# Will this change to a Trainium2 kernel pass its check?

The kernel runs 3 model parts in a row (gemma1b, dsv2, olmo1) on the 8 cores of one Trainium2 chip. It is written with Tile and Bass and kept as a source tree under src/, which a build step joins into one file. The check builds it, runs it in the instruction-level simulator with the race detector on, and compares the outputs with a reference. The source before the change passes.

## The change

~~~diff
--- a/src/dsv2/inputs.py
+++ b/src/dsv2/inputs.py
@@ -15,18 +15,20 @@
 def load_tiles(k, name, k0, k1, after=()):
     out = {"w_q": "d_wq_raw", "w_lift": "d_lift", "w_o": "d_wo"}[name]
     k.m.setdefault(("loaded", out), []).append(k.stream.load(k.sb[out][:, k0:k1, :], tiles(k.ins[f"dsv2_{name}"], k0, k1), after))
-def load_up(k, name, *starts, after=()):
+def load_up(k, name, *starts, after=(), ahead=None):
     for k0 in starts:
         out = k.sb[f"d_{name}"][:, FF * k0 : FF * (k0 + 4)].rearrange("p (c m n) -> p c m n", m=2, n=FF)
-        k.m.setdefault(f"d_{name}", []).append(k.stream.load(out, row_pairs(k.ins[f"dsv2_w_{name}"], k0 // 2, k0 // 2 + 2), after))
+        src, step = row_pairs(k.ins[f"dsv2_w_{name}"], k0 // 2, k0 // 2 + 2), 1 if ahead else 2
+        pairs = [(out[:, c : c + step], src[:, c : c + step]) for c in range(0, 2, step)]
+        k.m.setdefault(f"d_{name}", []).append(k.stream.pieces(pairs, after, ahead=ahead))
 def zero_down(k):
     for rows in (slice(32, 64), slice(64, 128)):
         k.pool.wait(k.pool.last)
         k.m["d_down zeros"] = k.pool.done(k.nc.gpsimd.memset(k.sb["d_down"][rows, 5, :], 0.0))
-def load_down(k, after):
+def load_down(k, after=()):
     for j in range(6):
         rows = 128 if j < 5 else HIDDEN[5][1]
         src = k.ins["dsv2_w_down"][128 * j : 128 * j + rows, :]
         ready = [after, k.m["folded"], k.m["d_down zeros"], k.m["d_prob", 1, 1] if j == 4 else None]
-        k.m.setdefault("d_down", []).append(k.stream.load(k.sb["d_down"][0:rows, j, :], src, ready, run=1024))
+        k.m.setdefault(("d_down", j // 3), []).append(k.stream.load(k.sb["d_down"][0:rows, j, :], src, ready, run=1024, ahead=3))
 
--- a/src/dsv2/mlp.py
+++ b/src/dsv2/mlp.py
@@ -38,9 +38,9 @@
 def down(k, g, n, bank, parts=(0, 1)):
     sb, (i, quad) = k.sb, divmod(n, 2)
     y = k.banks.acc(bank, 128, 512).rearrange("p (s c) -> p s c", s=4)
-    k.pe.wait(k.m["d_down"], k.banks.free[bank] if parts[0] == 0 else None)
+    k.pe.wait(k.banks.free[bank] if parts[0] == 0 else None)
     for part in parts:
-        k.pe.wait(k.m["d_hid", g, part])
+        k.pe.wait(k.m["d_down", part], k.m["d_hid", g, part])
         for j in range(3 * part, 3 * part + 3):
             w = sb["d_down"][:, j, :].rearrange("p (s i c) -> p i s c", s=8, i=2)[:, i, 4 * quad : 4 * quad + 4, :]
             t = mm(k, y, sb[f"d_hid{g}"][:, j, :], w, j == 0, j == 5, mark=j == 3 * part + 2)
--- a/src/dsv2/plan.py
+++ b/src/dsv2/plan.py
@@ -29,6 +29,6 @@
     row("D", 1024, ("d_a", [128, FF + PAD], BF))
     row("D", 3584, ("y1_tok", [128, 2, 256], BF), *((f"d_hid{g}", [128, 6, EACH], BF) for g in range(GROUPS)), ("x2b", [128, 2, 256], BF))
     row("D", 7680, ("y1f", [48, 256], BF))
-    for name, place_ in (("src0", 12800), ("src1", 17408), ("dst0", 8704), ("dst1", 32768)):
+    for name, place_ in (("src0", 27136), ("src1", 17408), ("dst0", 8704), ("dst1", 32768)):
         row("D", place_, (f"d_y_{name}", [128, 8, 2, EACH], BF))
 
--- a/src/olmo1/plan.py
+++ b/src/olmo1/plan.py
@@ -9,10 +9,10 @@
     row("D", 36864, ("o_v1", [128, 16, 128], BF))
     row("D", 21504, ("o_v2", [128, 16, 128], BF))
     row("D", 50368, ("o_wo", [128, 16, 256], BF))
-    at = row("D", 27168, ("o_e", [96, 128], F32), ("o_qk", [128, 4, 48], BF),
+    at = row("D", 13312, ("o_e", [96, 128], F32), ("o_qk", [128, 4, 48], BF),
              ("o_vT", [128, 96], F32), ("o_q", [128, 96], BF), ("o_qxk", [128, 96], F32))
-    assert at <= 31232
+    assert at <= 15360
     row("D", 8704, ("o_pb", [96, 1024], BF), ("o_pT", [128, 8, 96], BF))
-    row("D", 25632, ("o_cg", [128, 16, 48], BF))
+    row("D", 15360, ("o_cg", [128, 16, 48], BF))
     row("D", 31232, ("o_s", [128, 96], F32))
 
--- a/src/phases/dsv2.py
+++ b/src/phases/dsv2.py
@@ -11,11 +11,10 @@
     if sent == "kvT":
         inputs.load_tiles(k, "w_o", 0, 16, k.m["kvT", 0].ready)
         inputs.load_up(k, "gate", 8, 12)
-    elif sent == "d_mix":
-        inputs.load_up(k, "up", 0, after=[k.m["d_mix", 0].read, k.m["w parts", 1].read])
+        inputs.load_up(k, "up", 0, 4, after=k.m["w parts", 1].read, ahead=2)
     else:
-        inputs.load_up(k, "up", 4, 8, 12, after=k.m["xg", 0].read)
-        inputs.load_down(k, k.m["d_mix", 1].read)
+        inputs.load_up(k, "up", 8, 12, after=k.m["xg", 0].read)
+        inputs.load_down(k)
 def projections(k, g, banks):
     project.rotary(k, g, banks[0])
     for part, bank in zip((2, 0), banks[1:]):
@@ -58,7 +57,6 @@
     project.query(k, 1, 1, banks[3])
     for h in (0, 1):
         attend.mix(k, 0, h, h)
-    stream_behind(k, "d_mix")
     take_projections(k, 1, banks, (7, 2))
     for g in (0, 1):
         finish.spread_rows(k, g)
@@ -86,10 +84,9 @@
         attend.turn_probs(k, 1, h, bank)
     for h, bank in ((0, 6), (1, 7)):
         attend.mix(k, 1, h, bank)
-    stream_behind(k, "mixes")
+    stream_behind(k, "xg")
     act_tables.use(k, "exp tanh")
     g_mlp.down_part(k, 2, 1, 1, True)
-    out.seed(k, 1, 4)
     g_mlp.down_part(k, 2, 2, 5, False)
     finish.turn_all_rows(k, 0, (6, 7))
     finish.turn_all_rows(k, 1, (6, 7))
--- a/src/phases/last.py
+++ b/src/phases/last.py
@@ -10,17 +10,14 @@
     mlp.up(k, 0, 0, 1)
     mlp.hidden(k, 0, 0)
     for n in range(3):
-        inputs.load_keys(k, n, k.m["up done", 2])
+        inputs.load_keys(k, n, k.m["up done", 2], 5)
+    project.prepare(k)
     mlp.up(k, 0, 1, 0)
     mlp.turn_hidden(k, 0, 0, True)
-    out.w_o(k, 1, 4)
-    out.take(k, 1, 4)
-    mlp.up(k, 0, 1, 1, 0, 4)
-    out.send(k, 1, 4, 5)
-    mlp.up(k, 0, 1, 1, 4)
+    mlp.up(k, 0, 1, 1)
     mlp.hidden(k, 0, 1)
-    stream_for_olmo1(k)
     banks = (6, 7, 4, 5)
+    out.seed(k, 1, 0)
     for n in (0, 1):
         mlp.down(k, 0, n, banks[n], (0,))
     mlp.turn_hidden(k, 0, 1, False)
@@ -29,60 +26,65 @@
     for n in range(4):
         mlp.down(k, 0, n, banks[n], (1,))
     mlp.send_first(k)
-    finish.start(k, 2, 6)
-    finish.late_scale(k, 7)
+    out.w_o(k, 1, 0)
+    stream_for_olmo1(k)
+    out.take(k, 1, 0)
+    turn_keys(k, (6,), 0, on_act=True)
+    out.send(k, 1, 0, 3)
 def stream_for_olmo1(k):
     for i in range(3):
-        inputs.load_projection(k, i, [k.m["rows", "y0_0"], k.m["rows", "y0_1"], k.m["down 1", 2], k.m["seeded", 1]])
+        inputs.load_projection(k, i, [k.m["rows", "y0_0"], k.m["rows", "y0_1"], k.m["down 1", 2], k.m["seeded", 1]], 5)
     for part in (0, 1):
-        inputs.load_values(k, part, [k.m["query", 1, 1], k.m["kn", 1, 1], k.m["d_v", 1]])
+        inputs.load_values(k, part, [k.m["query", 1, 1], k.m["kn", 1, 1], k.m["d_v", 1]], 5)
     for part in (2, 3):
-        inputs.load_values(k, part, k.m["d_out", 1])
+        inputs.load_values(k, part, k.m["d_out", 1], 5)
 def second_group(k):
-    project.prepare(k)
+    finish.start(k, 2, 1)
+    turn_keys(k, (7, 4, 5), 1, 2, 3)
+    finish.late_scale(k, 2)
+    turn_keys(k, (6, 7, 4), 4, 5, 6)
+    finish.late_end(k, 2)
+    mlp.first_rows(k, 5, 6)
+    project.send(k)
+    turn_keys(k, (7, 4, 5, 6, 7), 7, 8, 9, 10, 11)
     out.scales(k, 1)
+    finish.turn_rows(k, 2, (4, 5))
+    for part in (4, 5):
+        inputs.load_values(k, part, [k.m["y0 read"], k.m["y", 2].read], 5)
     mlp.up(k, 1, 0, 0)
-    finish.late_end(k, 5)
-    finish.turn_rows(k, 2, (6, 7))
-    for part in (4, 5):
-        inputs.load_values(k, part, [k.m["y0 read"], k.m["y", 2].read])
     mlp.up(k, 1, 0, 1)
     mlp.hidden(k, 1, 0)
-    mlp.first_rows(k, 7, 6)
-    project.send(k)
+    mlp.rows(k, 0, 6)
+def olmo1(k):
+    project.center(k, 4)
     mlp.up(k, 1, 1, 0)
+    project.token_scales(k, 4)
     mlp.turn_hidden(k, 1, 0, True)
+    project.project(k, 5)
+    project.spread_scales(k, 4)
     mlp.up(k, 1, 1, 1)
     mlp.hidden(k, 1, 1)
     inputs.load_wo(k, [k.m["d_up", 1, 1, 1], k.m["d_mix", 1].read])
-    turn_keys(k, (4, 5), 0, 1)
-    mlp.turn_hidden(k, 1, 1, True)
-    turn_keys(k, (6, 7, 4, 5), 2, 3, 4, 5, 6, 7, 8)
-    mlp.rows(k, 0, 6)
-def olmo1(k):
-    project.center(k, 4)
-    turn_keys(k, (7, 5), 9, 10, on_act=True)
-    project.token_scales(k, 4)
-    mlp.down(k, 1, 0, 0)
-    project.project(k, 5)
-    project.spread_scales(k, 4)
-    mlp.down(k, 1, 1, 1)
     project.rotate(k, 4, 5)
-    turn_keys(k, (7,), 11)
-    mlp.down(k, 1, 2, 2)
+    mlp.down(k, 1, 0, 6, (0,))
+    mlp.down(k, 1, 1, 7, (0,))
     for name in ("y0_0", "y0_1", "y0_2"):
         k.finished.output(k.sp, name)
     attend.scores(k, 0, 96, 4)
-    attend.turn_scores(k, 4, 5, 6)
-    attend.softmax(k, 5, 6)
-    mlp.down(k, 1, 3, 3)
-    attend.turn_probs(k, (5, 7), 6)
+    mlp.turn_hidden(k, 1, 1, True)
+    attend.turn_scores(k, 4, 5, 2)
+    attend.softmax(k, 5, 2)
+    for n, bank in ((0, 6), (1, 7)):
+        mlp.down(k, 1, n, bank, (1,))
+    attend.turn_probs(k, (5, 3), 2)
+    mlp.down(k, 1, 2, 6)
     attend.mix(k, 0, 4)
     attend.mix(k, 1, 4)
-    mlp.rows(k, 1, 6, (0,))
-    warm(k, 3, 4)
+    mlp.down(k, 1, 3, 7)
+    mlp.rows(k, 1, 0, (0,))
+    warm(k, 3, 1)
     o_out.w_o(k, 4)
-    mlp.rows(k, 1, 7, (1,))
+    mlp.rows(k, 1, 0, (1,))
 def dsv2_mlp_and_olmo1(k):
     first_group(k)
     second_group(k)
~~~

## Review

The diff moves d_y_src0 in src/dsv2/plan.py from offset 12800 to 27136 and moves the o_e row and o_cg in the other plan. This look, from that hunk, asks which tiles of region D are placed around 12800, 13312, 15360 and 27136 in the dsv2 plan.

~~~text
$ cat -n src/dsv2/plan.py | sed -n '1,40p'
1	from src.common.kit import BF, F32
2	from src.dsv2.config import EACH, FF, GROUPS, PAD
3	def place(k):
4	    row = k.sb.row
5	    row("C", 0, ("pair_gains", [9, 256], BF))
6	    row("C", 0, ("d_wq", [128, 9, 384], BF), ("d_wkv", [128, 9, 192], BF), ("d_lift", [128, 4, 512], BF), ("d_wo", [128, 16, 256], BF),
7	        ("d_down", [128, 6, 2048], BF))
8	    at = row("C", 24704, ("d_wq_raw", [128, 16, 384], BF), ("d_wkv_raw", [128, 16, 192], BF))
9	    assert at <= k.sb.at["d_down"] + 5 * 4096
10	    row("A", 0, ("d_gate", [128, 16 * FF], BF), ("d_up", [128, 16 * FF], BF))
11	    at = row("D", 43712, *((f"yr{h}", [128, 8, 11, 16], BF) for h in (0, 1)),
12	             *((f"kvT{h}", [128, 512], BF) for h in (0, 1)), *((f"kv_src{h}", [128, 64], BF) for h in (0, 1)),
13	             *((f"k_raw{h}", [128, 128], BF) for h in (0, 1)))
14	    at = row("D", at, ("qn", [128, 2, 256], BF), ("q_raw", [128, 256], BF), ("q_rot", [128, 256], BF), ("d_t1", [128, 128], F32),
15	        ("d_t2", [128, 128], F32), ("d_cosT", [128, 256], BF), ("d_sinT", [128, 256], BF), ("d_mix_src", [128, 2, 128], BF),
16	        ("k_rot", [128, 256], BF), ("kn", [128, 2, 256], BF), ("fold", [128, 384], F32))
17	    assert k.sb.at["fold"] == 58304 and at <= 60096
18	    row("D", 56768, ("fold2", [128, 384], F32))
19	    row("D", 60096, ("x2", [128, 2, 256], F32))
20	    row("D", 0, ("lat_sq0", [128, 4, 128], BF), ("lat_r0", [128, 128], F32), ("d_prob0", [128, 2, 128], F32), ("d_probn0", [128, 2, 128], BF),
21	        ("d_probT0", [128, 2, 128], BF), ("d_v", [128, 2, 256], BF), ("d_mix0", [128, 8, 2, 128], BF))
22	    row("D", 8704, ("lat_sq1", [128, 4, 128], BF), ("lat_r1", [128, 128], F32), ("d_probn1", [128, 2, 256], BF), ("d_probT1", [128, 2, 256], BF))
23	    row("D", 13312, ("d_mix1", [128, 8, 2, 128], BF))
24	    row("D", 49344, ("xg1", [128, 8, 258], BF))
25	    row("C", 41088, ("d_prob1", [128, 2, 256], F32))
26	    row("D", 27136, ("xg0", [128, 8, 258], BF), ("xg_src", [128, 2, 258], BF))
27	    row("D", 2560, ("x2_sq", [128, 2, 256], BF))
28	    row("D", 42176, ("d_th", [128, 384], F32))
29	    row("D", 1024, ("d_a", [128, FF + PAD], BF))
30	    row("D", 3584, ("y1_tok", [128, 2, 256], BF), *((f"d_hid{g}", [128, 6, EACH], BF) for g in range(GROUPS)), ("x2b", [128, 2, 256], BF))
31	    row("D", 7680, ("y1f", [48, 256], BF))
32	    for name, place_ in (("src0", 12800), ("src1", 17408), ("dst0", 8704), ("dst1", 32768)):
33	        row("D", place_, (f"d_y_{name}", [128, 8, 2, EACH], BF))
~~~

Old src0 at 12800 reaches into d_mix1 at 13312, which 8 by 2 by 128 values of 2 bytes end at 17408; new src0 at 27136 shares its start with xg0. The size of src0 needs EACH, not shown. This look, from the olmo1 plan hunk, asks which OLMo tiles share the new places of o_e, o_cg and src0.

~~~text
$ cat -n src/olmo1/plan.py | sed -n '1,30p'
1	from src.common.kit import BF, F32
2	def place(k):
3	    row = k.sb.row
4	    row("B", 0, ("o_kT", [128, 96, 128], BF), ("o_w", [128, 3, 16, 256], BF))
5	    at = row("C", 0, ("o_v0", [128, 64, 128], BF), ("o_c", [128, 16, 48], BF), ("o_sq", [128, 16, 48], BF), ("o_mix", [128, 8, 2, 48], BF))
6	    assert at <= 22656
7	    row("A", 44160, ("y1T", [128, 8, 2, 48], BF))
8	    row("D", 46016, ("y1_first", [128, 2, 48], BF))
9	    row("D", 36864, ("o_v1", [128, 16, 128], BF))
10	    row("D", 21504, ("o_v2", [128, 16, 128], BF))
11	    row("D", 50368, ("o_wo", [128, 16, 256], BF))
12	    at = row("D", 27168, ("o_e", [96, 128], F32), ("o_qk", [128, 4, 48], BF),
13	             ("o_vT", [128, 96], F32), ("o_q", [128, 96], BF), ("o_qxk", [128, 96], F32))
14	    assert at <= 31232
15	    row("D", 8704, ("o_pb", [96, 1024], BF), ("o_pT", [128, 8, 96], BF))
16	    row("D", 25632, ("o_cg", [128, 16, 48], BF))
17	    row("D", 31232, ("o_s", [128, 96], F32))
~~~

The dsv2 plan left EACH open, and the down hunk now waits for ("d_down", part) after the bank wait. This look, from that hunk, asks how down, first_rows, send_first and the hidden tiles wait, and what they write into d_y_src0.

~~~text
$ cat -n src/dsv2/mlp.py | sed -n '1,80p'
1	import concourse.bass as bass
2	from src.common.kit import ACT, ALU
3	from src.common.ops import act_copy, activate, copy, mm, stt, tt, turn
4	from src.dsv2.config import FF, PAD, PARTS
5	BANKS = ((0, 2), (1, 3))
6	FIRST = 48
7	def pad_hidden(k):
8	    k.pool.wait(k.m["d_prob", 0, 0], k.m["d_prob", 0, 1])
9	    k.m["d_zeros"] = k.pool.done(k.nc.gpsimd.memset(k.sb["d_a"][:, FF : FF + PAD], 0.0))
10	def up(k, g, part, which, k0=0, k1=16):
11	    sb, w, bank, (h0, n) = k.sb, ("d_gate", "d_up")[which], BANKS[part][which], PARTS[part]
12	    k.pe.wait(k.m[w][0], k.m["xg", g], k.banks.free[bank] if k0 == 0 else None)
13	    for kt in range(k0, k1):
14	        k.pe.wait(k.m[w][kt // 4])
15	        t = mm(k, k.banks.acc(bank, 128, n), sb[f"xg{g}"][:, kt // 2, 128 * (kt % 2) : 128 * (kt % 2) + 128],
16	               sb[w][:, FF * kt + h0 : FF * kt + h0 + n], kt == 0, kt == 15, mark=kt == k1 - 1)
17	    k.m["d_up", g, part, which] = t
18	def hidden(k, g, part):
19	    sb, (gate, up_), (h0, n) = k.sb, BANKS[part], PARTS[part]
20	    a, th = sb["d_a"][:, h0 : h0 + n], sb["d_th"][:, 0:n]
21	    k.act.wait(k.m["d_up", g, part, 0], k.m["x2_half", g], k.m.get("d_th free"))
22	    t = activate(k, th, k.banks.acc(gate, 128, n), ACT.Tanh, scale=sb[f"x2_half{g}"][:])
23	    k.dve.wait(t, k.m["turned", 0, part] if g else None)
24	    s = k.banks.free[gate] = k.m["d_th free"] = stt(k.dve, a, th, 1.0, k.banks.acc(gate, 128, n), ALU.add, ALU.mult)
25	    k.dve.wait(s, k.m["d_up", g, part, 1], k.m["x2_square", g])
26	    k.m["d_hid rows", g, part] = k.banks.free[up_] = stt(k.dve, a, k.banks.acc(up_, 128, n), sb[f"x2_square{g}"][:], a, ALU.mult, ALU.mult)
27	def turn_hidden(k, g, part, on_act):
28	    sb, bank = k.sb, BANKS[part][0]
29	    k.pe.wait(k.m["d_hid rows", g, part], k.m["d_zeros"], k.banks.free[bank])
30	    for j in range(3):
31	        at = 128 * (3 * part + j)
32	        t = turn(k, k.banks.turn(bank, 128, 128, 128 * j), sb["d_a"][:, at : at + 128], k.c["ident"], mark=j == 2)
33	    k.m["turned", g, part] = t
34	    out, src = sb[f"d_hid{g}"][:, 3 * part : 3 * part + 3, :], k.banks.turn(bank, 128, 384).rearrange("p (j t) -> p j t", j=3)
35	    lane = k.act if on_act else k.dve
36	    lane.wait(t)
37	    k.m["d_hid", g, part] = k.banks.free[bank] = act_copy(k, out, src) if on_act else copy(k.dve, out, src)
38	def down(k, g, n, bank, parts=(0, 1)):
39	    sb, (i, quad) = k.sb, divmod(n, 2)
40	    y = k.banks.acc(bank, 128, 512).rearrange("p (s c) -> p s c", s=4)
41	    k.pe.wait(k.m["d_down"], k.banks.free[bank] if parts[0] == 0 else None)
42	    for part in parts:
43	        k.pe.wait(k.m["d_hid", g, part])
44	        for j in range(3 * part, 3 * part + 3):
45	            w = sb["d_down"][:, j, :].rearrange("p (s i c) -> p i s c", s=8, i=2)[:, i, 4 * quad : 4 * quad + 4, :]
46	            t = mm(k, y, sb[f"d_hid{g}"][:, j, :], w, j == 0, j == 5, mark=j == 3 * part + 2)
47	    if parts[-1] == 0:
48	        return
49	    src, dst = sb[f"d_y_src{g}"], sb[f"d_y_dst{g}"]
50	    lane, out = (k.dve, k.act)[n % 2], src[:, 4 * quad : 4 * quad + 4, i, :]
51	    lane.wait(t)
52	    e = k.banks.free[bank] = act_copy(k, out, y) if n % 2 else copy(k.dve, out, y)
53	    k.m["d_y part", g, n] = e
54	    if g and quad:
55	        after = [k.m["d_y part", g, n - 1], e, k.m["y1T"]]
56	        k.m["d_y", g, i] = [k.exchange.scatter(dst[:, :, i, :], src[:, :, i, :], "R p S c -> S p R c", after=after)]
57	def send_first(k):
58	    src, dst, word = k.sb["d_y_src0"], k.sb["d_y_dst0"], "R p S i c -> S p R i c"
59	    after = [*(k.m["d_y part", 0, n] for n in range(4)), k.m["d_mix", 1]]
60	    sends = [k.exchange.scatter(dst[rows], src[rows], word, after=after) for rows in (slice(0, FIRST), slice(FIRST, 128))]
61	    k.m["d_y first"], k.m["d_y", 0, 0], k.m["d_y", 0, 1] = sends[0], sends, sends
62	def _sums(k, g, bank, tokens, tiles):
63	    count = tiles[-1] + 1 - tiles[0]
64	    y = k.banks.acc(bank, tokens, 128 * count)
65	    for r in range(8):
66	        t = mm(k, y, k.c["ident"][0:tokens, 0:tokens], k.sb[f"d_y_dst{g}"][0:tokens, r, tiles[0] : tiles[-1] + 1, :], r == 0, r == 7, mark=r == 7)
67	    return y, t
68	def first_rows(k, bank, turn_bank):
69	    sb = k.sb
70	    k.pe.wait(k.m["d_y first"], k.banks.free[bank])
71	    y, t = _sums(k, 0, bank, FIRST, (0, 1))
72	    k.dve.wait(t, k.m["x2", 0])
73	    a = k.banks.free[bank] = tt(k.dve, sb["y1f"][:], y, sb["x2"][0:FIRST, 0, :], ALU.add)
74	    k.pe.wait(a, k.banks.free[turn_bank])
75	    for m in (0, 1):
76	        t = turn(k, k.banks.turn(turn_bank, 128, FIRST, FIRST * m), sb["y1f"][:, bass.ds(m, 128, step=2)], k.c["ident"][0:FIRST, 0:FIRST], mark=m == 1)
77	    k.dve.wait(t)
78	    k.m["y1 first"] = k.banks.free[turn_bank] = copy(k.dve, sb["y1_first"][:], k.banks.turn(turn_bank, 128, 2 * FIRST).rearrange("p (m t) -> p m t", m=2))
79	def rows(k, g, bank, tiles=(0, 1)):
80	    sb, cols = k.sb, slice(128 * tiles[0], 128 * tiles[-1] + 128)
~~~

The inputs hunk calls k.stream.pieces with an ahead value, and the phase hunk passes 5 to load_keys and others. This look, from the changed phase file, asks for the order of calls around second_group and olmo1 before the change, with turn_keys and its arguments.

~~~text
$ cat -n src/phases/last.py | sed -n '1,80p'
1	from src.common.warm import warm
2	from src.dsv2 import mlp, out
3	from src.gemma1b import finish
4	from src.olmo1 import attend, inputs, project
5	from src.olmo1 import out as o_out
6	from src.phases.keys import turn_keys
7	def first_group(k):
8	    out.scales(k, 0)
9	    mlp.up(k, 0, 0, 0)
10	    mlp.up(k, 0, 0, 1)
11	    mlp.hidden(k, 0, 0)
12	    for n in range(3):
13	        inputs.load_keys(k, n, k.m["up done", 2])
14	    mlp.up(k, 0, 1, 0)
15	    mlp.turn_hidden(k, 0, 0, True)
16	    out.w_o(k, 1, 4)
17	    out.take(k, 1, 4)
18	    mlp.up(k, 0, 1, 1, 0, 4)
19	    out.send(k, 1, 4, 5)
20	    mlp.up(k, 0, 1, 1, 4)
21	    mlp.hidden(k, 0, 1)
22	    stream_for_olmo1(k)
23	    banks = (6, 7, 4, 5)
24	    for n in (0, 1):
25	        mlp.down(k, 0, n, banks[n], (0,))
26	    mlp.turn_hidden(k, 0, 1, False)
27	    for n in (2, 3):
28	        mlp.down(k, 0, n, banks[n], (0,))
29	    for n in range(4):
30	        mlp.down(k, 0, n, banks[n], (1,))
31	    mlp.send_first(k)
32	    finish.start(k, 2, 6)
33	    finish.late_scale(k, 7)
34	def stream_for_olmo1(k):
35	    for i in range(3):
36	        inputs.load_projection(k, i, [k.m["rows", "y0_0"], k.m["rows", "y0_1"], k.m["down 1", 2], k.m["seeded", 1]])
37	    for part in (0, 1):
38	        inputs.load_values(k, part, [k.m["query", 1, 1], k.m["kn", 1, 1], k.m["d_v", 1]])
39	    for part in (2, 3):
40	        inputs.load_values(k, part, k.m["d_out", 1])
41	def second_group(k):
42	    project.prepare(k)
43	    out.scales(k, 1)
44	    mlp.up(k, 1, 0, 0)
45	    finish.late_end(k, 5)
46	    finish.turn_rows(k, 2, (6, 7))
47	    for part in (4, 5):
48	        inputs.load_values(k, part, [k.m["y0 read"], k.m["y", 2].read])
49	    mlp.up(k, 1, 0, 1)
50	    mlp.hidden(k, 1, 0)
51	    mlp.first_rows(k, 7, 6)
52	    project.send(k)
53	    mlp.up(k, 1, 1, 0)
54	    mlp.turn_hidden(k, 1, 0, True)
55	    mlp.up(k, 1, 1, 1)
56	    mlp.hidden(k, 1, 1)
57	    inputs.load_wo(k, [k.m["d_up", 1, 1, 1], k.m["d_mix", 1].read])
58	    turn_keys(k, (4, 5), 0, 1)
59	    mlp.turn_hidden(k, 1, 1, True)
60	    turn_keys(k, (6, 7, 4, 5), 2, 3, 4, 5, 6, 7, 8)
61	    mlp.rows(k, 0, 6)
62	def olmo1(k):
63	    project.center(k, 4)
64	    turn_keys(k, (7, 5), 9, 10, on_act=True)
65	    project.token_scales(k, 4)
66	    mlp.down(k, 1, 0, 0)
67	    project.project(k, 5)
68	    project.spread_scales(k, 4)
69	    mlp.down(k, 1, 1, 1)
70	    project.rotate(k, 4, 5)
71	    turn_keys(k, (7,), 11)
72	    mlp.down(k, 1, 2, 2)
73	    for name in ("y0_0", "y0_1", "y0_2"):
74	        k.finished.output(k.sp, name)
75	    attend.scores(k, 0, 96, 4)
76	    attend.turn_scores(k, 4, 5, 6)
77	    attend.softmax(k, 5, 6)
78	    mlp.down(k, 1, 3, 3)
79	    attend.turn_probs(k, (5, 7), 6)
80	    attend.mix(k, 0, 4)
~~~

The listings and the diff show that send_first waits for the four d_y parts, that down waits for its bank to be free where it starts with part 0, and that prepare now runs before out.w_o of group 1, whose mix tile holds the new o_cg place. This look, from the moved project.prepare call, asks which tiles prepare, send, center and project write, and behind which waits.

~~~text
$ cat -n src/olmo1/project.py | sed -n '1,80p'
1	from src.common.kit import ALU, BF, F32, X
2	from src.common.norms import column_sums, over_tiles, over_tokens, pooled_end, pooled_start, squares
3	from src.common.ops import copy, mm, stt, ts, tt
4	def prepare(k):
5	    sb, dve = k.sb, k.dve
6	    temp = sb.tiny("o_rot_t", [128, 128], F32)
7	    dve.wait(k.m["tables"], k.m["gains"])
8	    a = ts(dve, temp[:], k.c["ident"], k.g["cos"], ALU.mult)
9	    dve.wait(a)
10	    k.m["o_rot"] = stt(dve, sb.tiny("o_rot", [128, 128], BF)[:], k.c["swap128"], k.g["sin"], temp[:], ALU.mult, ALU.add)
11	    mask = sb.tiny("o_mask", [96, 8], F32)
12	    by_slot = k.c["ident"][0:96, 0:96].rearrange("p (h m j) -> p j h m", h=2, j=4)
13	    k.m["o_mask"] = dve.done(k.nc.vector.tensor_reduce(out=mask[:].rearrange("p (j h) -> p j h", h=2), in_=by_slot, axis=X, op=ALU.add))
14	    k.pool.wait(k.pool.last)
15	    k.m["ones_f"] = k.pool.done(k.nc.gpsimd.memset(sb.tiny("ones_f", [128, 1], F32)[:], 1.0))
16	def send(k):
17	    k.m["y1T"] = k.exchange.gather(k.sb["y1T"][:].rearrange("p r m t -> p r (m t)"), k.sb["y1_first"][:].rearrange("p m t -> p (m t)"), "R p f -> S p R f",
18	                                     after=[k.m["y1 first"]])
19	def center(k, bank):
20	    sb, y = k.sb, k.sb["y1T"][:].rearrange("p r m t -> p (r m) t")
21	    mean, t = column_sums(k, bank, [y[:, j, :] for j in range(16)], sb["over2048"][:], [k.m["y1T"], k.m["over2048"]])
22	    k.dve.wait(k.m["y1T"], t)
23	    k.m["o_cg"], k.m["o_sq"] = [], []
24	    for i in (slice(0, 8), slice(8, 16)):
25	        c = k.banks.free[bank] = tt(k.dve, sb["o_c"][:, i, :], y[:, i, :], over_tiles(mean, 8), ALU.subtract)
26	        k.dve.wait(c)
27	        k.m["o_cg"].append(tt(k.dve, sb["o_cg"][:, i, :], sb["o_c"][:, i, :], over_tokens(k.g["o_a"][:, i], 48), ALU.mult))
28	        k.m["o_sq"].append(squares(k, sb["o_c"][:, i, :], c, sb["o_sq"][:, i, :]))
29	def project(k, bank):
30	    out = k.banks.acc(bank, 128, 288).rearrange("p (t b) -> p t b", t=6)
31	    k.pe.wait(k.banks.free[bank], k.m["eps"])
32	    mm(k, k.banks.acc(bank, 128, 288), k.sb["ones"][:], k.sb["zero"][:].to_broadcast([128, 288]), True, False)
33	    for piece in (0, 1):
34	        k.pe.wait(k.m["o_cg"][piece], [k.m["o_w", i][2 * piece : 2 * piece + 2] for i in range(3)])
35	        for part in range(6):
36	            for j in range(8 * piece, 8 * piece + 8):
37	                t = mm(k, out[:, part, :], k.sb["o_w"][:, part // 2, j, 128 * (part % 2) : 128 * (part % 2) + 128], k.sb["o_cg"][:, j, :],
38	                       False, part == 5 and j == 15, mark=j == 15)
39	    k.m["o_qkv"] = t
40	def token_scales(k, bank):
41	    k.m["o_total"] = pooled_start(k, k.sb["o_sq"][:], k.m["o_sq"], k.sb.tiny("o_total", [48, 1], F32)[:], 2048, bank)
42	def spread_scales(k, bank):
43	    scale, t = pooled_end(k, k.sb["o_total"][:], k.m["o_total"], bank)
44	    k.dve.wait(t)
45	    k.m["o_scale"] = k.banks.free[bank] = copy(k.dve, k.sb.tiny("o_scale", [128, 48], F32)[:], scale)
46	def rotate(k, bank, qkv_bank):
47	    sb, dve = k.sb, k.dve
48	    qkv = k.banks.acc(qkv_bank, 128, 288).rearrange("p (t b) -> p t b", t=6)
49	    dve.wait(k.m["o_qkv"], k.m["o_scale"])
50	    a = tt(dve, sb["o_qk"][:], qkv[:, 0:4, :], over_tiles(sb["o_scale"][:], 4), ALU.mult)
51	    k.m["o_vT"] = k.banks.free[qkv_bank] = tt(dve, sb["o_vT"][:].rearrange("p (h b) -> p h b", h=2), qkv[:, 4:6, :], over_tiles(sb["o_scale"][:], 2), ALU.mult)
52	    k.pe.wait(a, k.m["o_rot"], k.banks.free[bank])
53	    rot = k.banks.acc(bank, 128, 192)
54	    t = mm(k, rot, sb["o_rot"][:], sb["o_qk"][:].rearrange("p a b -> p (a b)"), True, True, mark=True)
55	    dve.wait(t)
56	    k.m["o_q"] = copy(dve, sb["o_q"][:], rot[:, 0:96])
57	    dve.wait(k.m["o_q"])
58	    k.m["o_qxk"] = k.banks.free[bank] = tt(dve, sb["o_qxk"][:], sb["o_q"][:], rot[:, 96:192], ALU.mult)
~~~

The order of first_group is known from the diff: seed at bank 0, then w_o, take and send of group 1 with argument 3. This look, from those calls, asks which banks and tiles out.seed, out.w_o, out.take and out.send use.

~~~text
$ cat -n src/dsv2/out.py | sed -n '1,70p'
1	import concourse.bass as bass
2	from src.common.kit import ACT, ALU, F32, I32, X
3	from src.common.norms import over_tokens
4	from src.common.ops import activate, copy, mm, stt, ts, tt, turn
5	from src.dsv2.config import EPS, YT
6	def seed(k, g, bank):
7	    sb, x2 = k.sb, k.banks.acc(bank, 128, 256)
8	    k.pe.wait(k.m["y0 side", g], k.m["ones"], k.banks.free[bank])
9	    mm(k, x2, sb["ones"][:], sb["zero"][:].to_broadcast([128, 256]), True, False)
10	    for m in (0, 1):
11	        y = sb[f"y0_side{g}"][:, bass.ds((k.pe_pid * 2 + m) % YT, 1), :].rearrange("p o t -> p (o t)")
12	        k.m["seeded", g] = mm(k, x2[:, 128 * m : 128 * m + 128], y, k.c["ident"], False, False, mark=m == 1)
13	def w_o(k, g, bank):
14	    sb, x2 = k.sb, k.banks.acc(bank, 128, 256)
15	    k.pe.wait(k.m["d_mix", g], k.m["loaded", "d_wo"])
16	    for j in range(16):
17	        k.m["d_out", g] = mm(k, x2, sb[f"d_mix{g}"][:, j // 2, j % 2, :], sb["d_wo"][:, j, :], False, j == 15, mark=j == 15)
18	def take(k, g, bank):
19	    sb, dve, x2 = k.sb, k.dve, k.banks.acc(bank, 128, 256)
20	    dve.wait(k.m["d_out", g])
21	    a = k.m["x2b", g] = copy(dve, sb["x2b"][:, g, :], x2)
22	    k.act.wait(a)
23	    k.m["x2 sums", g] = activate(k, sb["x2_sq"][:, g, :], x2, ACT.Square, accum=sb["xg_src"].bitcast(F32)[:, g, 128:129])
24	def send(k, g, bank, turn_bank):
25	    sb, dve, turned = k.sb, k.dve, k.banks.turn(turn_bank, 128, 256)
26	    k.pe.wait(k.m["x2b", g], k.banks.free[turn_bank])
27	    for m in (0, 1):
28	        t = turn(k, turned[:, 128 * m : 128 * m + 128], sb["x2b"][:, g, bass.ds(m, 128, step=2)], k.c["ident"], mark=m == 1)
29	    dve.wait(t, k.m["gains"])
30	    by_tile = lambda a: a.rearrange("p (m t) -> p m t", m=2)
31	    a = k.banks.free[turn_bank] = tt(dve, by_tile(sb["xg_src"][:, g, 0:256]), by_tile(turned), over_tokens(k.g["d_m"], 128), ALU.mult)
32	    k.m["xg", g] = k.exchange.gather(sb[f"xg{g}"].bitcast(I32)[:], sb["xg_src"].bitcast(I32)[:, g, :], "R p c -> S p R c", after=[a, k.m["x2 sums", g]])
33	    dve.wait(k.m["x2 sums", g])
34	    k.m["x2", g] = k.banks.free[bank] = copy(dve, sb["x2"][:, g, :], k.banks.acc(bank, 128, 256))
35	def scales(k, g):
36	    sb = k.sb
37	    total, half, square = (sb.tiny(f"x2_{n}{g}", [128, 1], F32)[:] for n in ("total", "half", "square"))
38	    k.dve.wait(k.m["xg", g])
39	    parts = sb[f"xg{g}"].bitcast(F32)[:, :, 128:129].rearrange("p r c -> p c r")
40	    a = k.dve.done(k.nc.vector.tensor_reduce(out=total, in_=parts, axis=X, op=ALU.add))
41	    k.dve.wait(a)
42	    a = ts(k.dve, total, total, 4.0 / 2048, ALU.mult, 4 * EPS, ALU.add)
43	    k.pool.wait(a, k.pool.last)
44	    a = k.m["x2_half", g] = tt(k.pool, half, total, sb["minus_half"][:], ALU.pow)
45	    k.dve.wait(a)
46	    k.m["x2_square", g] = stt(k.dve, square, half, 2.0, half, ALU.mult, ALU.mult)
~~~

The diff removes one stream_behind call and renames another to xg. This look, from that hunk in the dsv2 phase, asks what is sent, loaded and computed around them.

~~~text
$ cat -n src/phases/dsv2.py | sed -n '1,80p'
1	from src.common import act_tables
2	from src.common.warm import warm
3	from src.dsv2 import attend, inputs, lift, mlp, out, project
4	from src.gemma1b import finish
5	from src.gemma1b import mlp as g_mlp
6	from src.phases.mlp import late, late_gelu
7	def stream_before(k):
8	    inputs.load_up(k, "gate", 0, after=[k.m["y", 1].ready, k.m["x1", 2], k.m["y_attn", 1]])
9	    inputs.load_up(k, "gate", 4, after=k.m["yr", 0].read)
10	def stream_behind(k, sent):
11	    if sent == "kvT":
12	        inputs.load_tiles(k, "w_o", 0, 16, k.m["kvT", 0].ready)
13	        inputs.load_up(k, "gate", 8, 12)
14	    elif sent == "d_mix":
15	        inputs.load_up(k, "up", 0, after=[k.m["d_mix", 0].read, k.m["w parts", 1].read])
16	    else:
17	        inputs.load_up(k, "up", 4, 8, 12, after=k.m["xg", 0].read)
18	        inputs.load_down(k, k.m["d_mix", 1].read)
19	def projections(k, g, banks):
20	    project.rotary(k, g, banks[0])
21	    for part, bank in zip((2, 0), banks[1:]):
22	        project.query(k, g, part, bank)
23	def take_projections(k, g, banks, rotate_banks):
24	    project.take_rotary(k, g, banks[0])
25	    for part, bank in zip((2, 0, 1), banks[1:]):
26	        project.take_query(k, g, part, bank)
27	    project.rotate_keys(k, g, rotate_banks[0])
28	    project.rotate_queries(k, g, rotate_banks[1])
29	def first_half(k):
30	    banks = (5, 6, 7, 0)
31	    project.latents(k, 0, 4)
32	    project.send_latents(k, 0, 4)
33	    finish.send(k, 1)
34	    projections(k, 0, banks)
35	    project.query(k, 0, 1, banks[3])
36	    take_projections(k, 0, banks, (4, 5))
37	    stream_behind(k, "kvT")
38	    late(k, 5)
39	    late(k, 6)
40	    warm(k, 6, 2)
41	    lift.latent_squares(k, 0)
42	    for h, bank in ((0, 6), (1, 7)):
43	        lift.keys(k, 0, h, bank)
44	    lift.latent_scales(k, 0, 4)
45	    lift.values(k, 0, 5)
46	    for h, bank in ((0, 6), (1, 7)):
47	        lift.scale_keys(k, 0, h, bank)
48	    for h in (0, 1):
49	        attend.scores(k, 0, h, h)
50	    project.latents(k, 1, 2)
51	    attend.exps(k, 0, (0, 1))
52	    project.send_latents(k, 1, 2)
53	    attend.probs(k, 0)
54	    banks = (3, 4, 5, 6)
55	    projections(k, 1, banks)
56	    for h, bank in ((0, 7), (1, 2)):
57	        attend.turn_probs(k, 0, h, bank)
58	    project.query(k, 1, 1, banks[3])
59	    for h in (0, 1):
60	        attend.mix(k, 0, h, h)
61	    stream_behind(k, "d_mix")
62	    take_projections(k, 1, banks, (7, 2))
63	    for g in (0, 1):
64	        finish.spread_rows(k, g)
65	    mlp.pad_hidden(k)
66	    late_gelu(k)
67	def second_half(k):
68	    out.seed(k, 0, 3)
69	    warm(k, 12, 0)
70	    lift.latent_squares(k, 1)
71	    out.w_o(k, 0, 3)
72	    out.take(k, 0, 3)
73	    for h, bank in ((0, 4), (1, 5)):
74	        lift.keys(k, 1, h, bank)
75	    out.send(k, 0, 3, 2)
76	    lift.latent_scales(k, 1, 6)
77	    lift.values(k, 1, 7)
78	    for h, bank in ((0, 4), (1, 5)):
79	        lift.scale_keys(k, 1, h, bank)
80	    for h in (0, 1):
~~~

Prepare writes tiny tiles alone; center writes o_cg after y1T. xg0 is read by up and scales before down writes src0. Open: who else lies in region D near 27136 and 32768, and what ahead means. This look, from ahead, src0 and the load calls in the diff, asks where rows of A and D are placed and where pieces and ahead are defined.

~~~text
$ grep -rnE 'row\("[AD]"|def pieces|ahead|\("w parts"|"d_down"|"folded"\]|"y0 read"|"d_prob"|"up done"' src
src/olmo1/inputs.py:6:def load_keys(k, n, after=(), ahead=None):
src/olmo1/inputs.py:7:    k.m["keys", n] = k.stream.pieces(_by_eights(k.ins["olmo1_k_past"], k.sb["o_kT"][:, 32 * n : 32 * n + 32, :], 32 * n, 4), after, run=1024, ahead=ahead)
src/olmo1/inputs.py:8:def load_projection(k, i, after, ahead=None):
src/olmo1/inputs.py:10:    k.m["o_w", i] = k.stream.pieces([(out[:, c : c + 2], row_pairs(w, c, c + 2)) for c in range(0, 8, 2)], after, ahead=ahead)
src/olmo1/inputs.py:11:def load_values(k, part, after=(), ahead=None):
src/olmo1/inputs.py:13:    k.m["o_v", part] = k.stream.pieces(_by_eights(k.ins["olmo1_v_past"], out, 16 * part, 2), after, run=1024, ahead=ahead)
src/olmo1/plan.py:7:    row("A", 44160, ("y1T", [128, 8, 2, 48], BF))
src/olmo1/plan.py:8:    row("D", 46016, ("y1_first", [128, 2, 48], BF))
src/olmo1/plan.py:9:    row("D", 36864, ("o_v1", [128, 16, 128], BF))
src/olmo1/plan.py:10:    row("D", 21504, ("o_v2", [128, 16, 128], BF))
src/olmo1/plan.py:11:    row("D", 50368, ("o_wo", [128, 16, 256], BF))
src/olmo1/plan.py:12:    at = row("D", 27168, ("o_e", [96, 128], F32), ("o_qk", [128, 4, 48], BF),
src/olmo1/plan.py:15:    row("D", 8704, ("o_pb", [96, 1024], BF), ("o_pT", [128, 8, 96], BF))
src/olmo1/plan.py:16:    row("D", 25632, ("o_cg", [128, 16, 48], BF))
src/olmo1/plan.py:17:    row("D", 31232, ("o_s", [128, 96], F32))
src/gemma1b/inputs.py:38:def load_up(k, name, part, k0, k1, after=(), ahead=None):
src/gemma1b/inputs.py:41:    k.m.setdefault((name, part), []).append(k.stream.load(out, tiles(k.ins[f"gemma1b_{name}"], k0, k1)[:, :, c0:c1], after, ahead=ahead))
src/gemma1b/mlp.py:28:    k.m["up done", g] = t
src/gemma1b/plan.py:6:    row("A", 0, ("x_tok", [128, 3, 1152], BF), ("xT", [128, 9, 384], BF), ("w_k", [128, 9, 256], BF), ("w_v", [128, 9, 256], BF),
src/gemma1b/plan.py:11:    row("D", 43712, ("y0_rows0", [128, 1152], BF))
src/gemma1b/plan.py:12:    row("D", 58560, ("y0_rows1", [128, 768], BF))
src/gemma1b/plan.py:13:    row("D", 59840, ("pairs", [128, 64], BF), ("pairs8", [64, 32], BF))
src/gemma1b/plan.py:16:    at = row("D", 0, ("mask", [128, 2, 384], BF), ("cos", [128, 3, 128], BF), ("sin", [128, 3, 128], BF), ("head_gains", [1, 512], BF),
src/gemma1b/plan.py:21:    at = row("D", at, ("mixT", [128, 2, 192], BF), ("cos_q", [128, 2, 128], BF), ("sin_q", [128, 2, 128], BF))
src/gemma1b/plan.py:23:    at = row("D", 32768, ("xo", [128, KT, OWN], BF), ("x1", [128, KT, OWN], F32), ("nsq", [128, KT, OWN], BF), ("yg", [128, KT, OWN], F32))
src/gemma1b/plan.py:25:        at = row("D", at, (f"h_src{g}", [128, KT, EACH], BF), (f"yr_src{g}", [128, KT + 2, EACH], BF))
src/gemma1b/plan.py:26:    at = row("D", at, ("y0_tok", [16, 1152], BF))
src/gemma1b/plan.py:29:        row("D", BLOCK * g + 4096, (f"y_src{g}", [128, 1152], BF), (f"y_dst{g}", [128, 1152], BF))
src/gemma1b/plan.py:30:    row("D", BLOCK * 2, ("hT2", [128, 8, KT, EACH], BF), ("hid2", [128, 7, 128], BF), ("gate2", [128, 7, 128], BF))
src/gemma1b/plan.py:31:    at = row("D", 43712, *((f"hT{g}", [128, 8, KT, EACH], BF) for g in (0, 1)), *((f"hid{g}", [128, 7, 128], BF) for g in (0, 1)),
src/gemma1b/finish.py:49:    k.pool.wait(k.m["yr", g], k.m["up done", 2], k.pool.last)
src/gemma1b/finish.py:63:    k.m["y0 read"] = k.m["rows", "y0_2"].read
src/phases/last.py:13:        inputs.load_keys(k, n, k.m["up done", 2])
src/phases/last.py:48:        inputs.load_values(k, part, [k.m["y0 read"], k.m["y", 2].read])
src/common/stream.py:11:    def load(self, out, in_, after=(), run=None, ahead=None):
src/common/stream.py:18:        if ahead:
src/common/stream.py:19:            sp.wait(self.issued[-ahead])
src/common/stream.py:23:    def pieces(self, pairs, after=(), run=None, ahead=None):
src/common/stream.py:24:        return [self.load(out, in_, after, run, ahead) for out, in_ in pairs]
src/dsv2/inputs.py:25:        k.m["d_down zeros"] = k.pool.done(k.nc.gpsimd.memset(k.sb["d_down"][rows, 5, :], 0.0))
(66 lines in all)
~~~

The grep placed a row of xo, x1, nsq and yg at D 32768, which is also d_y_dst1, and row maps y_src and y_dst per group; ahead indexes issued. The new order puts project.send before finish.turn_rows, and peers write dst1 behind y1T. This look asks which of those tiles start, late_scale, late_end and turn_rows read.

~~~text
$ cat -n src/gemma1b/finish.py | sed -n '1,75p'
1	from src.common.kit import ALU, F32, I32
2	from src.common.norms import over_tiles, pooled_end, pooled_start, squares, token_scale
3	from src.common.ops import act_copy, copy, tt, turn
4	from src.gemma1b.config import D, EACH, KT
5	from src.gemma1b.mlp import total
6	from src.gemma1b.out import norm_end, norm_room, norm_start, own
7	def start(k, g, bank):
8	    y, ready = total(k, g, bank)
9	    k.banks.free[bank] = norm_start(k, g, y, ready, k.g["g_m2"])
10	def y0_of(k, g):
11	    return k.sb[f"yr_src{g}"][:, 0:9, :]
12	def end(k, g, bank):
13	    sb, y = k.sb, y0_of(k, g)
14	    a = norm_end(k, g, bank)
15	    k.dve.wait(a)
16	    sq, yg = norm_room(k, g)
17	    k.m["y0b", g] = tt(k.dve, y, yg, sb["x1"][:, :, own(g)], ALU.add)
18	    k.m["y0 sq", g] = squares(k, y, k.m["y0b", g], sq)
19	def late_scale(k, bank):
20	    k.m["late scale"] = pooled_start(k, norm_room(k, 2)[0], k.m["norm sq", 2], k.sb["n_total"][:], D, bank)
21	def late_end(k, bank):
22	    sb, yg = k.sb, norm_room(k, 2)[1]
23	    scale, t = pooled_end(k, sb["n_total"][:], k.m["late scale"], bank)
24	    k.dve.wait(k.m["norm gained", 2], t)
25	    a = k.banks.free[bank] = tt(k.dve, yg, yg, over_tiles(scale, KT), ALU.mult)
26	    k.dve.wait(a)
27	    k.m["y0b", 2] = tt(k.dve, y0_of(k, 2), yg, sb["x1"][:, :, own(2)], ALU.add)
28	def scale(k, g, bank):
29	    sb, src = k.sb, k.sb[f"yr_src{g}"]
30	    ones = [sb["twos"][:] if kt < 7 else sb["ones"][:] for kt in range(KT)]
31	    ready = [k.m["y0 sq", g], k.m["twos"]]
32	    scale = src.bitcast(F32)[:].rearrange("p a b -> p (a b)")[:, 72:88]
33	    k.m["y0 scale", g] = token_scale(k, norm_room(k, g)[0], ready, scale, 2048, bank, ones)
34	def send(k, g):
35	    sb, src = k.sb, k.sb[f"yr_src{g}"]
36	    k.m["yr", g] = k.exchange.gather(sb[f"yr{g}"].bitcast(I32)[:].rearrange("p r a b -> p r (a b)"), src.bitcast(I32)[:].rearrange("p a b -> p (a b)"),
37	                                      "R p f -> S p R f", after=[k.m["y0 scale", g], k.m["y0b", g]])
38	def _turn(k, n, src, outs, banks):
39	    done = []
40	    for b, k0, k1, out in ((banks[0], 0, 6, outs[0]), (banks[1], 6, 9, outs[1])):
41	        k.pe.wait(k.banks.free[b])
42	        for kt in range(k0, k1):
43	            t = turn(k, k.banks.turn(b, n, 128, 128 * (kt - k0)), src[:, kt, :], k.c["ident"], mark=kt == k1 - 1)
44	        k.act.wait(t)
45	        e = k.banks.free[b] = act_copy(k, out, k.banks.turn(b, n, 128 * (k1 - k0)))
46	        done.append(e)
47	    return done
48	def spread_rows(k, g):
49	    k.pool.wait(k.m["yr", g], k.m["up done", 2], k.pool.last)
50	    out = k.sb[f"y0_side{g}"][:].rearrange("p k (r t) -> p r k t", r=8)
51	    k.m["y0 side", g] = copy(k.pool, out, k.sb[f"yr{g}"][:, :, 0:9, :])
52	def turn_all_rows(k, g, banks):
53	    sb = k.sb
54	    k.pe.wait(k.m["y0 side", g])
55	    k.act.wait(k.m["y0 side", g], k.m["k_rot", 1], k.m["q_rot", 1])
56	    outs = (sb["y0_rows1"][:], sb["y0_rows2"][:]) if g else (sb["y0_rows0"][:, 0:768], sb["y0_rows0"][:, 768:1152])
57	    k.m["rows", f"y0_{g}"] = _turn(k, 128, sb[f"y0_side{g}"], outs, banks)
58	def turn_rows(k, g, banks):
59	    sb = k.sb
60	    k.pe.wait(k.m["y0b", g])
61	    done = _turn(k, EACH, y0_of(k, g), (sb["y0_tok"][:, 0:768], sb["y0_tok"][:, 768:1152]), banks)
62	    k.m["rows", "y0_2"] = k.exchange.gather(k.rows["y0_2"][:, :, :], sb["y0_tok"][:], after=done)
63	    k.m["y0 read"] = k.m["rows", "y0_2"].read
~~~

Open from the grep: the exact offsets of y_src2, x1, nsq and yg, since BLOCK, OWN and KT were not shown by it, and what of region A is live when up is loaded earlier. This look, from the lines of the gemma1b plan that the grep listed, asks for BLOCK and those rows.

~~~text
$ cat -n src/gemma1b/plan.py | sed -n '1,40p'
1	from src.common.kit import BF, F32
2	from src.gemma1b.config import EACH, FF, GROUPS, KT, OWN, PAD
3	BLOCK = 8704
4	def place(k):
5	    row = k.sb.row
6	    row("A", 0, ("x_tok", [128, 3, 1152], BF), ("xT", [128, 9, 384], BF), ("w_k", [128, 9, 256], BF), ("w_v", [128, 9, 256], BF),
7	        ("w_q", [128, 9, 256], BF), ("w_o", [128, 2, 1152], BF),
8	        *((f"w_{way}{a}", [128 - 64 * a, 1152], BF) for way in ("src", "dst") for a in (0, 1)))
9	    row("B", 0, ("w_gate", [128, KT * FF + PAD], BF), ("w_up", [128, KT * FF + PAD], BF), ("w_down", [128, 7, 1152], BF))
10	    row("B", 24576, *((f"y0_side{g}", [128, KT, 128], BF) for g in (0, 1)))
11	    row("D", 43712, ("y0_rows0", [128, 1152], BF))
12	    row("D", 58560, ("y0_rows1", [128, 768], BF))
13	    row("D", 59840, ("pairs", [128, 64], BF), ("pairs8", [64, 32], BF))
14	    k.sb.tiny("y0_rows2", [128, 384], BF)
15	    row("C", 22656, ("junk", [128, 3, 1152], BF), ("x48", [48, 1152], BF))
16	    at = row("D", 0, ("mask", [128, 2, 384], BF), ("cos", [128, 3, 128], BF), ("sin", [128, 3, 128], BF), ("head_gains", [1, 512], BF),
17	             ("ck", [128, 3, 256], F32), ("sk", [128, 3, 256], F32), ("cq", [128, 2, 256], F32), ("sq", [128, 2, 256], F32),
18	             ("kT", [128, 2, 384], BF), ("qT", [128, 2, 192], BF), ("v", [128, 3, 256], BF), ("t1", [128, 2, 256], F32),
19	             ("t2", [128, 2, 256], F32), ("kr", [128, 3, 256], BF), ("prob", [128, 2, 384], F32), ("probn", [128, 2, 384], BF),
20	             ("probT", [128, 3, 192], BF))
21	    at = row("D", at, ("mixT", [128, 2, 192], BF), ("cos_q", [128, 2, 128], BF), ("sin_q", [128, 2, 128], BF))
22	    assert at <= 32768
23	    at = row("D", 32768, ("xo", [128, KT, OWN], BF), ("x1", [128, KT, OWN], F32), ("nsq", [128, KT, OWN], BF), ("yg", [128, KT, OWN], F32))
24	    for g in range(GROUPS):
25	        at = row("D", at, (f"h_src{g}", [128, KT, EACH], BF), (f"yr_src{g}", [128, KT + 2, EACH], BF))
26	    at = row("D", at, ("y0_tok", [16, 1152], BF))
27	    assert at <= 43712
28	    for g in range(GROUPS):
29	        row("D", BLOCK * g + 4096, (f"y_src{g}", [128, 1152], BF), (f"y_dst{g}", [128, 1152], BF))
30	    row("D", BLOCK * 2, ("hT2", [128, 8, KT, EACH], BF), ("hid2", [128, 7, 128], BF), ("gate2", [128, 7, 128], BF))
31	    at = row("D", 43712, *((f"hT{g}", [128, 8, KT, EACH], BF) for g in (0, 1)), *((f"hid{g}", [128, 7, 128], BF) for g in (0, 1)),
32	             ("act1", [128, 2, 128], BF))
33	    assert at <= 58304
~~~

The diff shows that load_down keeps its waits on folded and, for row j of 4, on d_prob of group 1 and head 1, while its wait for the read of d_mix 1 is dropped. This look, from d_prob1 at C 41088 in the dsv2 plan and those waits, asks who writes and reads d_prob, with the two heads' marks.

~~~text
$ cat -n src/dsv2/attend.py | sed -n '1,65p'
1	from src.common.ops import act_copy, copy, mm, turn
2	from src.common.softmax import row_exps, row_probs
3	from src.dsv2.config import SCALE
4	def scores(k, g, h, bank):
5	    sb, rot, keys, q = k.sb, slice(64 * h, 64 * h + 64), 128 * (g + 1), slice(128 * g, 128 * g + 128)
6	    k.pe.wait([(k.m["kn", i, h], k.m["k_rot", i]) for i in range(g + 1)], k.m["query", g, h], k.m["q_rot", g], k.banks.free[bank])
7	    s = k.banks.acc(bank, 128, keys)
8	    mm(k, s, sb["qn"][:, h, q], sb["kn"][:, h, 0:keys], True, False)
9	    mm(k, s, sb["q_rot"][rot, q], sb["k_rot"][rot, 0:keys], False, False)
10	    t = mm(k, s[:, keys - 128 : keys], k.c["ident"], k.c["tri"], False, True, mark=True)
11	    k.m["d_scores", g, h] = (s, t, sb[f"d_prob{g}"][:, h, :], sb[f"d_probn{g}"][:, h, :])
12	def _parts(k, g):
13	    return [k.m["d_scores", g, 0], k.m["d_scores", g, 1]]
14	def exps(k, g, banks):
15	    k.m["d_exps", g] = row_exps(k, f"d{g}", _parts(k, g), SCALE)
16	    for h in (0, 1):
17	        k.banks.free[banks[h]] = k.m["d_exps", g][h]
18	def probs(k, g):
19	    k.m["d_prob", g, 0], k.m["d_prob", g, 1] = row_probs(k, f"d{g}", _parts(k, g), k.m["d_exps", g])
20	def turn_probs(k, g, h, bank):
21	    sb = k.sb
22	    k.pe.wait(k.m["d_prob", g, h], k.banks.free[bank])
23	    for b in range(g + 1):
24	        t = turn(k, k.banks.turn(bank, 128, 128, 128 * b), sb[f"d_probn{g}"][:, h, 128 * b : 128 * b + 128], k.c["ident"], mark=b == g)
25	    k.dve.wait(t)
26	    k.m["d_probT", g, h] = k.banks.free[bank] = copy(k.dve, sb[f"d_probT{g}"][:, h, :], k.banks.turn(bank, 128, 128 * (g + 1)))
27	def mix(k, g, h, bank):
28	    sb, out = k.sb, k.banks.acc(bank, 128, 128)
29	    k.pe.wait(k.m["d_probT", g, h], [k.m["d_v", i] for i in range(g + 1)], k.banks.free[bank])
30	    for b in range(g + 1):
31	        t = mm(k, out, sb["d_v"][:, b, 128 * h : 128 * h + 128], sb[f"d_probT{g}"][:, h, 128 * b : 128 * b + 128], b == 0, b == g, mark=b == g)
32	    k.act.wait(t, k.m["d_mix", 0].read if g else None)
33	    e = k.banks.free[bank] = act_copy(k, sb["d_mix_src"][:, h, :], out)
34	    if h:
35	        k.m["d_mix", g] = k.exchange.gather(sb[f"d_mix{g}"][:], sb["d_mix_src"][:], "R p h t -> S p R h t", after=[e])
~~~

The grep showed ahead as a wait on issued[-ahead] inside load in src/common/stream.py. This look, from that line, asks how the stream waits, counts its semaphores and turns, and whether ahead of 2, 3 or 5 can block.

~~~text
$ cat -n src/common/stream.py | sed -n '1,50p'
1	from src.common.lanes import Mark
2	def tiles(dram, k0, k1, p=128):
3	    return dram[p * k0 : p * k1, :].rearrange("(k p) c -> p k c", p=p)
4	def row_pairs(dram, c0, c1):
5	    return dram[256 * c0 : 256 * c1, :].rearrange("(c p m) n -> p c m n", p=128, m=2)
6	class Stream:
7	    def __init__(self, k, depth=16):
8	        self.k, self.depth, self.count = k, depth, 0
9	        self.ring = [k.tc.alloc_semaphore(f"stream{i}") for i in range(depth)]
10	        self.issued = []
11	    def load(self, out, in_, after=(), run=None, ahead=None):
12	        sp = self.k.sp
13	        sp.wait(after)
14	        turn, slot = divmod(self.count, self.depth)
15	        self.count += 1
16	        if turn:
17	            sp.wait(Mark(self.ring[slot], 16 * turn))
18	        if ahead:
19	            sp.wait(self.issued[-ahead])
20	        sp.eng.dma_start(out=out, in_=in_, **({"max_dma_last_dim": run} if run else {})).then_inc(self.ring[slot], 16)
21	        self.issued.append(Mark(self.ring[slot], 16 * (turn + 1)))
22	        return self.issued[-1]
23	    def pieces(self, pairs, after=(), run=None, ahead=None):
24	        return [self.load(out, in_, after, run, ahead) for out, in_ in pairs]
~~~

The last lines showed that ahead adds a wait on an earlier stream mark, that turn_rows reads yr_src2 and not dst1, and that d_prob has one mark per head. The lane of each head in row_probs and the source read of w parts stay unread and are weighed as open. Does the changed kernel pass the check?

## Verdict

1. The change delays group 1's seed to just before the mlp.down calls of group 0 and its w_o, take and send until after send_first, moves d_y_src0 to D 27136 and o_e and o_cg to 13312 and 15360, loads up 0 and 4 in the kvT step, and drops the wait of the d_down loads for the read of d_mix 1.
2. Old src0 at 12800 reached into d_mix1 (13312 to 17408), which w_o of group 1 now reads later. New src0 lies on xg0. src/dsv2/mlp.py:51 waits for the last matmul of down, which follows up's reads on PE.
3. Center writes o_cg after y1T; first_rows and project.send follow w_o of group 1 in the new order, so d_mix1 has been read.
4. send_first still waits for d_mix 1 (line 59), which guards the peers' tiles under dst0.
5. project.send now precedes turn_rows, and peers write dst1 at D 32768 behind y1T. late_end, the DVE reader of x1 and yg, stands before first_rows; turn_rows reads yr_src2, placed after yg.
6. Each stream wait, ahead included, names a mark that already exists (stream.py:11-22), so a deadlock is unlikely.
7. Open: row 4 of d_down covers both heads of d_prob1 but waits for head 1's mark; row_probs was not read. Open too: up 4 waits for the read of w parts 1 and for stream marks, no longer for the read of xg 0, and the order of w_src0's read was not read. Both are likely covered, by the engine order of the heads and by earlier stream waits.
8. The d_prob1 overwrite weighs most; it likely comes out ordered.

Forecast: passes.

## The check

~~~text
tile_stack_gemma1b_dsv2_olmo1.py: 46 modules, 1992 lines
Relative error of output 0 in the simulator: 5.175e-03
Relative error of output 1 in the simulator: 6.796e-03
Relative error of output 2 in the simulator: 7.742e-03
1 passed
~~~

## What the pass rests on

The changed kernel passed, so the placement of src0 held, though the pass does not show why. The diff puts w_o of group 1 behind the mlp.down calls of group 0 in code order, so the move of src0 off d_mix1 carries much of the change. If src0 goes back to 12800, does the kernel fail at the reads of d_mix1?

d_y_src0 at D 27136 keeps the down outputs of group 0 away from d_mix1 at D 13312. out.w_o of group 1 now stands after mlp.down and send_first, so d_mix1 is live while DVE and ACT copy into d_y_src0. At 12800 the tile, 8 by 2 by 128 values of 2 bytes if EACH is 128, ends at 16896 and covers most of d_mix1. The matmuls of w_o should then read bytes last written through d_y_src0, and the gather of d_mix1 has no order with those copies.

~~~diff
--- a/src/dsv2/plan.py
+++ b/src/dsv2/plan.py
@@ -29,6 +29,6 @@
     row("D", 1024, ("d_a", [128, FF + PAD], BF))
     row("D", 3584, ("y1_tok", [128, 2, 256], BF), *((f"d_hid{g}", [128, 6, EACH], BF) for g in range(GROUPS)), ("x2b", [128, 2, 256], BF))
     row("D", 7680, ("y1f", [48, 256], BF))
-    for name, place_ in (("src0", 27136), ("src1", 17408), ("dst0", 8704), ("dst1", 32768)):
+    for name, place_ in (("src0", 12800), ("src1", 17408), ("dst0", 8704), ("dst1", 32768)):
         row("D", place_, (f"d_y_{name}", [128, 8, 2, EACH], BF))
 
~~~

The build should succeed. The run should fail on the shared bytes of d_y_src0 and d_mix1, likely with the message that the read of d_mix1 in out.w_o is potentially conflicting with a write to d_y_src0, or with a race on them.

~~~text
tile_stack_gemma1b_dsv2_olmo1.py: 46 modules, 1992 lines
E   concourse.bass_interp.WorkerRaceCondition: Worker process crashed during simulation: 1 (exit code 1), 2 (exit code 1), 3 (exit code 1), 4 (exit code 1), 5 (exit code 1), 6 (exit code 1), 7 (exit code 1), 8 (exit code 1)
E   Worker 1 raised bass_rust.RaceCondition: Multi-core race on timed_kernel/d_y_src0_216: prior op issued by core 2, current op issued by core 0 (detected on core 0)
E   WRITE(timed_kernel/d_y_src0_216) without proper synchronization with prior op WRITE(timed_kernel/d_mix1_203) that updates arrived14 to 6, but this WRITE only waited on arrived14 >= 0.
E   Prior Instruction I-2224 :  PL RemoteDMABroadcastHostgenTriggerAnt wait:S[lane_act]>=136 out=[dt.bfloat16@timed_kernel/d_mix1_203_set:[[2048, 128], [1, 2048]]] in=[dt.bfloat16@timed_kernel/d_mix_src_186_set:[[256, 128], [1, 256]]] contiguous_bytes=512 remote_sem=164 remote_sem_name=arrived14 local_sem_update=SyncUpdate(sync_type='semaphore', id=165, ant_name='read14', update_mode='sem-add-imm', update_value=16, update_reg=None) src_stride_d=0 src_stride_i=262144 src_stride_j=0 dst_stride_s=512 dst_stride_i=262144 dst_stride_j=0 dim_i=128 dim_j=1 dst_shared=False cce=0 cce_dtype=0 replica_group_size=8 port_peer_only=False  layer=timed_kernel
E   Current Instruction I-2485 : DVE TensorCopy wait:S[lane_pe]>=177 out=[dt.bfloat16@timed_kernel/d_y_src0_216_set:[[2048, 128], [256, 4], [1, 128]]] in=[dt.float32@bank6_set:[[512, 128], [1, 512]]]  update:S[lane_dve]++1 layer=timed_kernel
E   Prior WRITE AP: PhysicalAccessPattern(ap=[[2048, 128], [1, 256]], offset=512, dtype=dt.bfloat16, dynamic_ap_info=None, memref='timed_kernel/d_mix1_203', memsetref='timed_kernel/d_mix1_203_set', shape_register=None, bass_ap=None)
E   Current WRITE AP: PhysicalAccessPattern(ap=[[2048, 128], [256, 4], [1, 128]], offset=0, dtype=dt.bfloat16, dynamic_ap_info=None, memref='timed_kernel/d_y_src0_216', memsetref='timed_kernel/d_y_src0_216_set', shape_register=None, bass_ap=None)
E   Shadow view of prior WRITE:267
E   Shadow view of current WRITE:1523
E   Prior Instruction Traceback:
E     File "test_sim_stack_gemma1b_dsv2_olmo1.py", line 1161, in test_tile_stack_gemma1b_dsv2_olmo1
E       _rtest()
E     File "test_sim_stack_gemma1b_dsv2_olmo1.py", line 867, in test_tile_stack_gemma1b_dsv2_olmo1
E       _ret = tile_stack_gemma1b_dsv2_olmo1_kernel(tc, ins, outs)
E     File "src/main.py:26, in tile_stack_gemma1b_dsv2_olmo1_kernel
E       schedule__run(k)
E     File "src/schedule.py:6, in schedule__run
E       phases_dsv2__dsv2_attention(k)
E     File "src/phases/dsv2.py:96, in phases_dsv2__dsv2_attention
E       phases_dsv2__second_half(k)
E     File "src/phases/dsv2.py:86, in phases_dsv2__second_half
E       dsv2_attend__mix(k, 1, h, bank)
E     File "src/dsv2/attend.py:35, in dsv2_attend__mix
E       k.m["d_mix", g] = k.exchange.gather(sb[f"d_mix{g}"][:], sb["d_mix_src"][:], "R p h t -> S p R h t", after=[e])
E     File "src/common/exchange.py:26, in gather
E       return self._send(after, out, in_, repeat=word or "R p f -> S R p f")
E     File "src/common/exchange.py:13, in _send
E       trigger = pool.eng.remote_dma_broadcast_einops(out, in_, remote_sem=arrived, local_sem=read, **word)
E     File "concourse/bass.py", line 830, in remote_dma_broadcast_einops
E   Current Instruction Traceback:
E     File "test_sim_stack_gemma1b_dsv2_olmo1.py", line 1161, in test_tile_stack_gemma1b_dsv2_olmo1
E       _rtest()
E     File "test_sim_stack_gemma1b_dsv2_olmo1.py", line 867, in test_tile_stack_gemma1b_dsv2_olmo1
E       _ret = tile_stack_gemma1b_dsv2_olmo1_kernel(tc, ins, outs)
E     File "src/main.py:26, in tile_stack_gemma1b_dsv2_olmo1_kernel
E       schedule__run(k)
E     File "src/schedule.py:7, in schedule__run
E       phases_last__dsv2_mlp_and_olmo1(k)
E     File "src/phases/last.py:89, in phases_last__dsv2_mlp_and_olmo1
...
E     File "src/common/ops.py:26, in common_ops__copy
E       return lane.done(lane.eng.tensor_copy(out=out, in_=a))
E   caused by RuntimeError: in instruction I-2485: OpDebugInfo(OpDebugInfoData { op_name: None, tensorizer_id: None, filename: Some("tile_stack_gemma1b_dsv2_olmo1.py"), lineno: Some(328), bass_funcname: Some("common_ops__copy"), kernel_name: Some("test_tile_stack_gemma1b_dsv2_olmo1:timed_kernel"), 
E   (The other workers' errors are in this exception's `raised`, and on stderr.)
1 failed
~~~

## Why

In src/dsv2/plan.py the change moves d_y_src0 from D 12800, where it overlapped d_mix1, to 27136. In src/phases/last.py, out.w_o of group 1, whose PE wait names d_mix 1, stood ahead of the mlp.down calls of group 0, whose copies wait for their matmuls; now it stands behind them. With 12800 restored, worker 1 raised RaceCondition: core 2's gather into d_mix1 updates arrived14 to 6, and core 0's DVE copy into d_y_src0 only waited on arrived14 >= 0. No run isolates the moves of o_e, o_cg or the loads. In these runs, d_y_src0 over d_mix1 held with w_o of group 1 ahead of those calls and failed with it behind them, where the separate place held.

Read before the verdict: src/dsv2/plan.py:1-40, src/olmo1/plan.py:1-30, src/dsv2/mlp.py:1-80, src/phases/last.py:1-80, src/olmo1/project.py:1-80, src/dsv2/out.py:1-70, src/phases/dsv2.py:1-80, src/gemma1b/finish.py:1-75, src/gemma1b/plan.py:1-40, src/dsv2/attend.py:1-65, src/common/stream.py:1-50.
